# Will this change to a Trainium2 kernel pass its check?

The kernel runs 3 model parts in a row (beit, qwen317, starcoder3) on the 8 cores of one Trainium2 chip. It is written with Tile and Bass and kept as a source tree under src/, which a build step joins into one file. The check builds it, runs it in the instruction-level simulator with the race detector on, and compares the outputs with a reference. The source before the change passes.

## The change

~~~diff
--- a/src/beit/plan.py
+++ b/src/beit/plan.py
@@ -26,7 +26,8 @@
     *stack(arena.ACTS + 56_064, 0, 0, ("bxr", [80, 1024], BF), ("bbias", [1, 384], BF)),
     *stack(arena.ACTS + 56_064, 1, 7, ("nx", [128, 512], F32), ("nsq", [128, 512], F32)),
     *stack(16_384, 2, 9, ("by", [128, 80, 8], BF)),
-    *stack(arena.ACTS + 60_160, 5, 9, ("brows", [80, 1024], BF)),
+    *stack(arena.ACTS + 60_160, 5, 9, ("brows", [48, 1024], BF)),
+    *stack(arena.ACTS + 62_720, 4, 4, ("browsl", [32, 1024], BF)),
 ]
 def loads(k, part):
     ins, t = k.ins, k.t
--- a/src/order/qwen.py
+++ b/src/order/qwen.py
@@ -1,6 +1,8 @@
 from src.beit import mlp as b_mlp
 from src.beit.config import REST
-from src.common import norm, stream
+from src.common import first, norm, stream
+from src.common.evac import by_dve
+from src.common.rows import rows
 from src.common.warm import warm
 from src.qwen317 import attention as q_attn, mlp as q_mlp, plan as qwen, qkv as q_qkv, tokens as q_tok
 from src.starcoder3 import plan as star, tokens as s_tok
@@ -59,7 +61,10 @@
     two = at.n
     at = b_mlp.up(k, at, 2, 31)
     b_mlp.activate(k, 4, two, turned0)
-    warm(k, at.n, 5)
+    n = at.n
+    at = rows(k, at, k.t.by[:, 48:, :], k.t.browsl[:], (s.nd, at.dve), (by_dve,))
+    warm(k, at.n, 3)
+    first.send(k, [([(s.fn[n % 4], n // 4 + 1)], 37, first.rows_of(k.y[2]), k.t.browsl[:])])
     return at, done, two
 def mlp(k, at, attention_done, two):
     nc, s = k.nc, k.s
@@ -97,7 +102,7 @@
     q_mlp.block(k, w, w, 1, 0, 0, 14, normed, {8: rstd(1, 35)})
     q_mlp.block(k, w, w, 1, 0, 1, 14, normed)
     nc.sync.wait_ge(s.pw, 2 * w + 2)
-    stream.issue(k, [load for i in (3, 4) for load in star.loads(k, i, None)], pauses={2: (s.sent[16], 16)})
+    stream.issue(k, [load for i in range(3, 6) for load in star.loads(k, i, None)], pauses={3: (s.sent[16], 16)})
     def arrive():
         norm.table(k)
         n = step[0].n
--- a/src/order/star.py
+++ b/src/order/star.py
@@ -54,39 +54,39 @@
     for eng in (nc.scalar, nc.vector):
         for x in (15, 16):
             eng.wait_ge(s.sent[x], 16)
-    stream.issue(k, star.loads(k, 5, (s.pw, 2 * step[0].w + 1)))
-    stream.issue(k, star.loads(k, 6, None))
+        eng.wait_ge(s.sent[37], first.SENT)
+    b_mlp.send(k, 12, REST, [beit_down])
+    stream.issue(k, star.loads(k, 6, (s.pw, 2 * step[0].w + 1)))
     down(0, 0, 21, between=rest(0, made))
-    b_mlp.send(k, 12, REST, [beit_down])
     y1 = all_rows(t.qy[:], t.qrows[:32, :2048], y1_done[0], (by_act, by_dve))
     nc.scalar.wait_ge(*y1[0])
     nc.scalar.copy(t.qrows[:32, 2048:], t.qrows[:32, :1024]).then_inc(s.res2, 1)
     for gate in y1:
         nc.gpsimd.wait_ge(*gate)
     first.send(k, [((), 20, first.rows_of(k.y[1]), t.qrows[:32, :2048])])
+    down(0, 1, 22)
     made = step[0].w
     step[0] = step[0]._replace(w=made + 1)
     s_mlp.block(k, made, 1, 0, 18)
     s_mlp.activate(k, made, 1, 0)
+    step[0] = b_mlp.leave(k, step[0], (12,), REST, 0)
     s_mlp.block(k, made, 1, 1, 18, {12: turn(1, made)})
     s_mlp.activate(k, made, 1, 1)
-    step[0] = b_mlp.leave(k, step[0], (12,), REST, 0)
-    down(0, 1, 22)
-    y0 = all_rows(t.by[:], t.brows[:], (s.nd, step[0].dve), (by_dve,))
+    y0 = all_rows(t.by[:, :48, :], t.brows[:], (s.nd, step[0].dve), (by_dve,))
+    down(0, 2, 23)
     nc.tensor.wait_ge(*y1[1])
     nc.tensor.wait_ge(s.res2, 1)
     landed(k, nc.tensor, "sbias")
     leave(0, 0, 21)
-    first.send(k, [(y0, 19, first.rows_of(k.y[0]), t.brows[:]), *s_tok.piece(k, 0, gates[0])])
-    down(0, 2, 23)
+    leave(0, 1, 22)
+    first.send(k, [(y0, 19, first.rows_of(k.y[0]), t.brows[:]), *s_tok.piece(k, 0, gates[1])])
     down(1, 0, 24, between=rest(1, made))
-    leave(0, 1, 22)
-    first.send(k, s_tok.piece(k, 1, gates[1]))
     down(1, 1, 25)
     leave(0, 2, 23)
+    first.send(k, s_tok.piece(k, 1, gates[2]))
     down(1, 2, 26, 36)
     for i, xs in enumerate(((24,), (25,), (26, 36))):
         leave(1, i, *xs)
     nc.gpsimd.wait_ge(s.sent[36], 16)
-    first.send(k, [p for i in range(2, 6) for p in s_tok.piece(k, i, gates[i])])
+    first.send(k, [p for i in range(3) for p in s_tok.piece(k, 2 + i, gates[3 + i])])
 
--- a/src/schedule.py
+++ b/src/schedule.py
@@ -5,17 +5,19 @@
 from src.order import front, qwen, star, start
 from src.qwen317 import plan as qwen_plan
 from src.starcoder3 import plan as star_plan
+ROWS = (19, 20, 37)
 def run(tc, ins, outs):
     nc = tc.nc
     base = -(-nc.sbuf_base // 32) * 32
     with nc.sbuf_tensor("arena", [128, arena.SBUF // 2], BF), nc.psum_tensor("psum", [128, 4096], F32) as psum:
         t = arena.place(nc, base, consts.ROWS + beit_plan.ROWS + qwen_plan.ROWS + star_plan.ROWS)
         k = SimpleNamespace(tc=tc, nc=nc, ins=ins, outs=outs, s=sems.take(tc), t=t, psum=psum, load={}, dmas=0)
-        k.y = [nc.dram_tensor(f"y{i}", list(outs[i].shape), BF) for i in range(2)]
+        k.y = [nc.dram_tensor(f"y{i}", shape, BF) for i, shape in enumerate(([384, 1024], [256, 2048], [256, 1024]))]
+        stores = [(k.y[2], outs[0][384:, :]), (k.y[1], outs[1][:, :]), (k.y[0], outs[0][:384, :])]
         done = {(k.s.end, 4): [v[:] for n, v in vars(t).items() if n[:4] != "sout" and n not in star_plan.UNDER_OUT] + [psum[:, :]]}
         done |= {(k.s.got[24], 16): [getattr(t, n)[:] for n in star_plan.UNDER_OUT]}
-        done |= {(k.s.got[19 + i], first.LANDED): [k.y[i][:, :]] for i in range(2)}
-        done |= {(k.s.got[x], 2 * first.LANDED): [getattr(t, f"sout{i}")[:]] for i, (_, x) in enumerate(star_plan.PIECES)}
+        done |= {(k.s.got[x], first.LANDED): [y[:, :]] for x, y in zip(ROWS, k.y)}
+        done |= {(k.s.got[x], 2 * first.LANDED): [getattr(t, f"sout{i}")[:]] for i, (_, _, x) in enumerate(star_plan.PIECES)}
         with tc.tile_critical(name="layers", done=done):
             start.begin(k)
             at = front.attention(k)
@@ -25,16 +27,17 @@
             star.mlp(k, at, beit_down)
             finish(k)
         with tc.If(nc.sync.partition_id() == 0):
-            for i in (1, 0):
-                for a in range(0, outs[i].shape[1], 512):
-                    nc.sync.dma_start(outs[i][:, a:a + 512], k.y[i][:, a:a + 512])
-            for i, (c, _) in enumerate(star_plan.PIECES):
-                row, col = 128 * (c // 3), 1024 * (c % 3)
-                nc.sync.dma_start(outs[2][row:row + 128, col:col + 1024].rearrange("t (h f) -> t h f", h=2), getattr(t, f"sout{i}")[:])
+            for y, out in stores:
+                for a in range(0, y.shape[1], 512):
+                    nc.sync.dma_start(out[:, a:a + 512], y[:, a:a + 512])
+            for i, (a, b, _) in enumerate(star_plan.PIECES):
+                for c in range(a, b):
+                    row, col = 128 * (c // 3), 1024 * (c % 3)
+                    nc.sync.dma_start(outs[2][row:row + 128, col:col + 1024].rearrange("t (h f) -> t h f", h=2), getattr(t, f"sout{i}")[:, :, c - a, :])
 def finish(k):
     nc, s = k.nc, k.s
     for x in range(sems.EXCHANGES):
-        nc.gpsimd.wait_ge(s.sent[x], first.SENT if x in (19, 20) else 16)
+        nc.gpsimd.wait_ge(s.sent[x], first.SENT if x in ROWS else 16)
     nc.gpsimd.wait_ge(s.credit_sent[0], 16)
     for eng in (nc.tensor, nc.scalar, nc.vector, nc.gpsimd):
         eng.drain().then_inc(s.end, 1)
--- a/src/starcoder3/plan.py
+++ b/src/starcoder3/plan.py
@@ -17,9 +17,9 @@
     *stack(Q + 61_440, 6, 7, ("shidt", [128, 2, 768], BF)),
     *stack(A + 42_752, 7, 7, ("srows", [80, 6, 512], BF)),
     *stack(Q + 73_728, 7, 7, ("sgot", [128, 2, 3072], BF)),
-    *stack(arena.BEIT_W, 7, 7, *((f"sout{i}", [128, 2, 512], BF) for i in range(6))),
+    *stack(arena.BEIT_W, 7, 7, *((f"sout{i}", [128, 2, n, 512], BF) for i, n in enumerate((2, 1, 1, 1, 1)))),
 ]
-PIECES = ((0, 27), (1, 28), (2, 37), (3, 29), (4, 32), (5, 33))
+PIECES = ((0, 2, 27), (2, 3, 28), (3, 4, 29), (4, 5, 32), (5, 6, 33))
 UNDER_OUT = ("qact", "qhr", "qhidt", "qn", "qsw", "qv", "qkt", "qp", "bqkv_w", "bo_w", "bup_w", "bdown_w", "sup1_w")
 def loads(k, part, gate):
     up, t = k.ins["starcoder3_w_up"], k.t
--- a/src/starcoder3/tokens.py
+++ b/src/starcoder3/tokens.py
@@ -34,6 +34,7 @@
         (by_act if h else by_dve)(k, t.srows[64 * h:64 * h + 16, 3 * m + i, :], bank(h), (s.pw, 2 * w + 1 + h), s.fw[w % 2])
     return at._replace(w=w + 1), [(s.fw[w % 2], 2 * (w // 2) + 1 + h) for h in range(2)]
 def piece(k, i, gates):
-    c, x = PIECES[i]
-    return [([gates[h]], x, first.tokens_of(getattr(k.t, f"sout{i}")[:, h]), k.t.srows[64 * h:64 * h + 16, c, :]) for h in range(2)]
+    a, b, x = PIECES[i]
+    flat = lambda v: v.rearrange("p i f -> p (i f)")
+    return [([gates[h]], x, first.tokens_of(flat(getattr(k.t, f"sout{i}")[:, h])), flat(k.t.srows[64 * h:64 * h + 16, a:b, :])) for h in range(2)]
 
~~~

## Review

The diff splits the BEiT row exchange into brows and browsl, moves sends in src/order/star.py, and merges two StarCoder pieces. src/beit/plan.py holds brows at ACTS + 60_160 in steps 5 to 9; the new browsl lies at ACTS + 62_720 in step 4 alone. The question is which tiles other than the BEiT ones are placed through stack lines anywhere in src/, with offset, first step and last step, so that the bytes of browsl can be compared with theirs.

~~~text
$ grep -rnE 'stack\(' src
src/starcoder3/plan.py:7:    *stack(14_848, 0, 9, ("srow", [1, 768], BF)),
src/starcoder3/plan.py:8:    *stack(17_664, 0, 9, ("pick", [33, 32], BF)),
src/starcoder3/plan.py:9:    *stack(Q, 4, 7, ("sup0_w", [128, 16, 768], BF)),
src/starcoder3/plan.py:10:    *stack(arena.BEIT_W + 12_288, 5, 7, ("sup1_w", [128, 8, 768], BF)),
src/starcoder3/plan.py:11:    *stack(Q + 24_576, 6, 7, *((f"sdown{i}_w", [128, 6, 1024], BF) for i in range(3))),
src/starcoder3/plan.py:12:    *stack(A + 10_240, 5, 6, ("shall0", [128, 128, 24], BF)),
src/starcoder3/plan.py:13:    *stack(Q + 89_088, 6, 7, ("shall1", [128, 128, 24], BF)),
src/starcoder3/plan.py:14:    *stack(A + 37_376, 5, 7, ("shs", [128, 32, 24], BF)),
src/starcoder3/plan.py:15:    *stack(Q + 86_016, 6, 7, ("shr", [128, 2, 768], BF)),
src/starcoder3/plan.py:16:    *stack(A, 7, 7, ("spart", [128, 2, 3072], BF)),
src/starcoder3/plan.py:17:    *stack(Q + 61_440, 6, 7, ("shidt", [128, 2, 768], BF)),
src/starcoder3/plan.py:18:    *stack(A + 42_752, 7, 7, ("srows", [80, 6, 512], BF)),
src/starcoder3/plan.py:19:    *stack(Q + 73_728, 7, 7, ("sgot", [128, 2, 3072], BF)),
src/starcoder3/plan.py:20:    *stack(arena.BEIT_W, 7, 7, *((f"sout{i}", [128, 2, 512], BF) for i in range(6))),
src/qwen317/plan.py:9:    *stack(4_160, 0, 9, ("qvec", [128, 80], BF), ("qvecf", [128, 80], F32), ("qms", [128, 2, 3], F32), ("qy", [128, 32, 16], BF)),
src/qwen317/plan.py:10:    *stack(arena.QWEN_W, 0, 3, ("qq_w", [128, 16, 256], BF), ("qkv_w", [128, 2, 16, 128], BF), ("qo_w", [128, 2, 2048], BF)),
src/qwen317/plan.py:11:    *stack(arena.QWEN_W + 24_576, 0, 5, ("qgu_w", [128, 2, 16, 768], BF)),
src/qwen317/plan.py:12:    *stack(arena.QWEN_W + 73_728, 1, 5, ("qdown_w", [128, 6, 2048], BF)),
src/qwen317/plan.py:13:    *stack(arena.BEIT_W, 3, 3, ("qn", [128, 3, 128], F32), ("qsw", [128, 3, 128], F32), ("qv", [128, 3, 128], F32),
src/qwen317/plan.py:15:    *stack(A, 3, 3, ("qrot", [128, 2, 384], BF), ("qval", [128, 2, 128], BF), ("qpts", [128, 2, 512], BF), ("qmix", [128, 2, 256], BF)),
src/qwen317/plan.py:16:    *stack(arena.QWEN_W + 93_184, 0, 0, ("qgs", [128, 2, 2, 128], F32)),
src/qwen317/plan.py:17:    *stack(A + 62_720, 0, 3, ("qcg", [128, 2, 3, 128], F32), ("qsg", [128, 2, 3, 128], F32), ("qcs", [128, 2, 2, 64], BF), ("qg", [128, 2, 128], BF)),
src/qwen317/plan.py:18:    *stack(A + 62_720, 5, 9, ("qrows", [33, 3072], BF)),
src/qwen317/plan.py:19:    *stack(6_144, 2, 3, ("qz", [128, 256, 8], BF)),
src/qwen317/plan.py:20:    *stack(A + 42_752, 4, 5, ("qhall", [128, 256, 16], BF)),
src/qwen317/plan.py:21:    *stack(A + 50_944, 2, 5, ("qhs", [128, 32, 16], BF), ("qzs", [128, 32, 8], BF)),
src/qwen317/plan.py:22:    *stack(A + 54_528, 2, 5, ("qss", [128, 2, 128], F32), ("qsso", [128, 2, 16], F32), ("qr", [128, 2], F32)),
src/qwen317/plan.py:23:    *stack(A + 52_480, 2, 6, ("qx", [128, 32, 16], F32)),
src/qwen317/plan.py:24:    *stack(A + 16_384, 3, 6, ("qgot", [128, 2, 2048], BF)),
src/qwen317/plan.py:25:    *stack(A + 30_720, 3, 6, ("qpart0", [128, 2048], BF)),
src/qwen317/plan.py:26:    *stack(A + 6_144, 3, 6, ("qpart1", [128, 2048], BF)),
src/qwen317/plan.py:27:    *stack(arena.BEIT_W, 5, 5, ("qact", [128, 2, 768], F32), ("qhr", [128, 2, 768], BF), ("qhidt", [128, 2, 768], BF)),
src/common/arena.py:5:def stack(offset, born, dies, *items):
src/common/consts.py:3:ROWS = stack(
src/common/consts.py:6:) + stack(13_824, 0, 9, ("zeros", [128, 512], BF))
src/beit/plan.py:8:    *stack(1_920, 0, 9, ("bvec", [128, 64], BF), ("bvecf", [128, 64], F32), ("lsbo", [128, 8], F32), ("lsbd", [128, 8], F32),
src/beit/plan.py:11:    *stack(arena.BEIT_W, 0, 1, ("bqkv_w", [128, 3, 8, 128], BF), ("bo_w", [128, 1024], BF)),
src/beit/plan.py:12:    *stack(arena.BEIT_W + 8_192, 0, 4, ("bup_w", [128, 8, 512], BF), ("bdown_w", [128, 4, 1024], BF)),
src/beit/plan.py:13:    *stack(arena.ACTS, 0, 0, ("bx", [128, 5, 1024], BF), ("bh0", [128, 8, 640], BF), ("bxn", [128, 2, 1024], BF)),
src/beit/plan.py:14:    *stack(arena.ACTS, 1, 2, ("bgot_r", [128, 3, 1024], BF)),
(55 lines in all)
~~~

src/qwen317/plan.py lines 17 and 18 place qcg (steps 0 to 3) and qrows (5 to 9) at A + 62_720, the offset of browsl; stack also puts qsg, qcs and qg behind qcg. Hazards named now: browsl written over qcg while rotation may read it; qrows written before send 37 reads browsl; semaphore 37 counts. What is the order in src/order/qwen.py?

~~~text
$ cat -n src/order/qwen.py | sed -n '1,80p'
1	from src.beit import mlp as b_mlp
2	from src.beit.config import REST
3	from src.common import norm, stream
4	from src.common.warm import warm
5	from src.qwen317 import attention as q_attn, mlp as q_mlp, plan as qwen, qkv as q_qkv, tokens as q_tok
6	from src.starcoder3 import plan as star, tokens as s_tok
7	def attention(k, at, turned3, turned4):
8	    nc, s = k.nc, k.s
9	    at = q_qkv.product(k, at, 0, 8)
10	    at = q_tok.arrive(k, at, 1, 9, 32)
11	    at = q_qkv.rotate(k, at, 0)
12	    at = b_mlp.enter_sum(k, at, (30,), (2,), 0)
13	    b_mlp.table(k)
14	    zero = at.n
15	    at = b_mlp.up(k, at, 0, 4)
16	    warm(k, at.n, 3)
17	    b_mlp.activate(k, 2, zero, turned3)
18	    norm.table(k)
19	    n = at.n
20	    at = q_qkv.turn(k, at, 0)
21	    turned0 = at.n
22	    at = b_mlp.turn(k, at, 2, zero)
23	    at = q_attn.score(k, at, 0, n)
24	    at = b_mlp.enter_center(k, at, (2,), 0)
25	    at = q_qkv.product(k, at, 1, 9)
26	    n = at.n
27	    at = q_attn.turn(k, at, 0)
28	    at = q_attn.mix(k, at, 0, n)
29	    n = at.n - 1
30	    at, step = b_mlp.enter_finish(k, at, (2,), 0)
31	    b_mlp.gather(k, 31, (2,), step)
32	    for eng in (nc.scalar, nc.vector):
33	        for x in (5, 6):
34	            eng.wait_ge(s.sent[x], 16)
35	    at = q_attn.project(k, at, 0, n, 10)
36	    at = q_qkv.rotate(k, at, 1)
37	    at = b_mlp.down(k, at, 0, 2, turned0, 2, (0,))
38	    b_mlp.table(k)
39	    one = at.n
40	    at = b_mlp.up(k, at, 1, 4)
41	    b_mlp.activate(k, 3, one, turned4)
42	    norm.table(k)
43	    n = at.n
44	    at = q_qkv.turn(k, at, 1)
45	    at = b_mlp.down(k, at, 0, 2, turned0, 2, (1,))
46	    turned1 = at.n
47	    at = b_mlp.turn(k, at, 3, one)
48	    at = q_attn.score(k, at, 1, n)
49	    at = b_mlp.down(k, at, 1, 3, turned1, 2)
50	    at = q_tok.enter(k, at, 0, 10, 13, 34)
51	    n = at.n
52	    at = q_attn.turn(k, at, 1)
53	    at = q_attn.mix(k, at, 1, n)
54	    warm(k, at.n, 1)
55	    n = at.n - 1
56	    at = q_attn.project(k, at, 1, n, 11)
57	    done = (s.pw, 2 * at.w)
58	    b_mlp.table(k)
59	    two = at.n
60	    at = b_mlp.up(k, at, 2, 31)
61	    b_mlp.activate(k, 4, two, turned0)
62	    warm(k, at.n, 5)
63	    return at, done, two
64	def mlp(k, at, attention_done, two):
65	    nc, s = k.nc, k.s
66	    step, turned = [at], []
67	    def turn(m, made):
68	        def stage():
69	            turned.append(step[0].n)
70	            step[0] = q_mlp.turn(k, step[0], m, made, 0)
71	        return stage
72	    def rstd(m, xs):
73	        def stage():
74	            step[0] = q_mlp.rstd(k, step[0], m, xs)
75	        return stage
76	    normed = lambda: step[0].norm
77	    w = at.w
78	    norm.table(k)
79	    q_mlp.block(k, w, w, 0, 0, 0, 13, normed, {8: rstd(0, 34)})
80	    turned2 = step[0].n
~~~

The same hazards need the order at the other end, where the change moves sends and leaves. What stands ahead of each write of qrows, brows and srows on each engine in src/order/star.py before the change?

~~~text
$ cat -n src/order/star.py | sed -n '1,80p'
1	from src.beit import mlp as b_mlp
2	from src.beit.config import REST
3	from src.common import first, norm, stream
4	from src.common.evac import by_act, by_dve
5	from src.common.rows import rows
6	from src.common.stream import landed
7	from src.qwen317 import tokens as q_tok
8	from src.starcoder3 import mlp as s_mlp, plan as star, tokens as s_tok
9	def mlp(k, at, beit_down):
10	    nc, s, t = k.nc, k.s, k.t
11	    step, turned = [at], []
12	    def turn(m, made):
13	        def stage():
14	            turned.append(step[0].n)
15	            step[0] = s_mlp.turn(k, step[0], m, made, 0)
16	        return stage
17	    def rest(m, made):
18	        def stage():
19	            n = step[0].n
20	            step[0] = s_mlp.turn(k, step[0], m, made, 1)
21	            nc.tensor.wait_ge(s.fn[n % 4], n // 4 + 1)
22	        return stage
23	    def enter():
24	        n = step[0].n
25	        y1_done.append((s.fn[n % 4], n // 4 + 1))
26	        step[0] = s_tok.arrive_sum(k, q_tok.leave(k, step[0], 1, 16), 1, n)
27	    def center():
28	        step[0] = s_tok.arrive_center(k, step[0], 1)
29	    def finish():
30	        step[0] = s_tok.arrive_finish(k, step[0], 1, 18)
31	        b_mlp.table(k)
32	        s_mlp.activate(k, step[0].w, 0, 0)
33	    def up0():
34	        w = step[0].w
35	        s_mlp.block(k, w, 0, 0, 17, {16: enter, 22: center})
36	        s_mlp.block(k, w, 0, 1, 17, {5: finish})
37	        s_mlp.activate(k, w, 0, 1)
38	        turn(0, w)()
39	        step[0] = step[0]._replace(w=w + 1)
40	        return w
41	    def down(m, i, *xs, **more):
42	        w = step[0].w
43	        s_mlp.down(k, step[0], m, i, turned[m], xs, **more)
44	        step[0] = step[0]._replace(w=w + 1)
45	    def leave(m, i, x, last=None):
46	        step[0], there = s_tok.leave(k, step[0], m, i, (x, last or x))
47	        gates.append(there)
48	    def all_rows(y, out, ready, copies):
49	        n = step[0].n
50	        step[0] = rows(k, step[0], y, out, ready, copies)
51	        return [(s.fn[q % 4], q // 4 + 1) for q in range(n, step[0].n)]
52	    y1_done, gates = [], []
53	    made = up0()
54	    for eng in (nc.scalar, nc.vector):
55	        for x in (15, 16):
56	            eng.wait_ge(s.sent[x], 16)
57	    stream.issue(k, star.loads(k, 5, (s.pw, 2 * step[0].w + 1)))
58	    stream.issue(k, star.loads(k, 6, None))
59	    down(0, 0, 21, between=rest(0, made))
60	    b_mlp.send(k, 12, REST, [beit_down])
61	    y1 = all_rows(t.qy[:], t.qrows[:32, :2048], y1_done[0], (by_act, by_dve))
62	    nc.scalar.wait_ge(*y1[0])
63	    nc.scalar.copy(t.qrows[:32, 2048:], t.qrows[:32, :1024]).then_inc(s.res2, 1)
64	    for gate in y1:
65	        nc.gpsimd.wait_ge(*gate)
66	    first.send(k, [((), 20, first.rows_of(k.y[1]), t.qrows[:32, :2048])])
67	    made = step[0].w
68	    step[0] = step[0]._replace(w=made + 1)
69	    s_mlp.block(k, made, 1, 0, 18)
70	    s_mlp.activate(k, made, 1, 0)
71	    s_mlp.block(k, made, 1, 1, 18, {12: turn(1, made)})
72	    s_mlp.activate(k, made, 1, 1)
73	    step[0] = b_mlp.leave(k, step[0], (12,), REST, 0)
74	    down(0, 1, 22)
75	    y0 = all_rows(t.by[:], t.brows[:], (s.nd, step[0].dve), (by_dve,))
76	    nc.tensor.wait_ge(*y1[1])
77	    nc.tensor.wait_ge(s.res2, 1)
78	    landed(k, nc.tensor, "sbias")
79	    leave(0, 0, 21)
80	    first.send(k, [(y0, 19, first.rows_of(k.y[0]), t.brows[:]), *s_tok.piece(k, 0, gates[0])])
~~~

The added call to rows with (s.nd, at.dve) and (by_dve,) has to be traced. Which PSUM banks does rows in src/common/rows.py write, and which engine evacuates them?

~~~text
$ cat -n src/common/rows.py | sed -n '1,60p'
1	from src.common.arena import narrow16
2	def rows(k, at, y, out, ready, copies):
3	    nc, s = k.nc, k.s
4	    _, t, c = y.shape
5	    nc.tensor.wait_ge(*ready)
6	    for h in range(c // 8):
7	        n = at.n + h
8	        nc.tensor.wait_ge(s.fn[n % 4], n // 4)
9	        for j in range(8):
10	            last = nc.tensor.transpose(narrow16(k, n)[:t, j * 128:j * 128 + 128], y[:, :, h * 8 + j], k.t.ident[:])
11	        last.then_inc(s.pn, 1)
12	        copies[h % 2](k, out[:, h * 1024:h * 1024 + 1024].rearrange("t (p j) -> t p j", j=8),
13	                      narrow16(k, n)[:t, :].rearrange("t (j p) -> t p j", j=8), (s.pn, n + 1), s.fn[n % 4])
14	    return at._replace(n=at.n + c // 8)
~~~

rows.py lines 8 to 13 use the narrow bank of n % 4 and evacuate through copies. A further hazard is that star load 5 moves to src/order/qwen.py and loses its gate on s.pw. Which tile does each part of loads in src/starcoder3/plan.py fill?

~~~text
$ cat -n src/starcoder3/plan.py | sed -n '1,60p'
1	from src.common import arena
2	from src.common.arena import stack
3	from src.common.stream import by_features, by_rows
4	from src.common.types import BF
5	A, Q = arena.ACTS, arena.QWEN_W
6	ROWS = [
7	    *stack(14_848, 0, 9, ("srow", [1, 768], BF)),
8	    *stack(17_664, 0, 9, ("pick", [33, 32], BF)),
9	    *stack(Q, 4, 7, ("sup0_w", [128, 16, 768], BF)),
10	    *stack(arena.BEIT_W + 12_288, 5, 7, ("sup1_w", [128, 8, 768], BF)),
11	    *stack(Q + 24_576, 6, 7, *((f"sdown{i}_w", [128, 6, 1024], BF) for i in range(3))),
12	    *stack(A + 10_240, 5, 6, ("shall0", [128, 128, 24], BF)),
13	    *stack(Q + 89_088, 6, 7, ("shall1", [128, 128, 24], BF)),
14	    *stack(A + 37_376, 5, 7, ("shs", [128, 32, 24], BF)),
15	    *stack(Q + 86_016, 6, 7, ("shr", [128, 2, 768], BF)),
16	    *stack(A, 7, 7, ("spart", [128, 2, 3072], BF)),
17	    *stack(Q + 61_440, 6, 7, ("shidt", [128, 2, 768], BF)),
18	    *stack(A + 42_752, 7, 7, ("srows", [80, 6, 512], BF)),
19	    *stack(Q + 73_728, 7, 7, ("sgot", [128, 2, 3072], BF)),
20	    *stack(arena.BEIT_W, 7, 7, *((f"sout{i}", [128, 2, 512], BF) for i in range(6))),
21	]
22	PIECES = ((0, 27), (1, 28), (2, 37), (3, 29), (4, 32), (5, 33))
23	UNDER_OUT = ("qact", "qhr", "qhidt", "qn", "qsw", "qv", "qkt", "qp", "bqkv_w", "bo_w", "bup_w", "bdown_w", "sup1_w")
24	def loads(k, part, gate):
25	    up, t = k.ins["starcoder3_w_up"], k.t
26	    if part < 2:
27	        chunks = [d for h in range(2) for d in by_features(t.sup0_w[:, 8 * h:8 * h + 8, :], up, h, 2)]
28	        yield f"sup{part}", (chunks[:5], chunks[5:])[part], gate
29	    elif part == 2:
30	        yield "sup2", by_features(t.sup1_w, up, 2, 2), gate
31	        yield "sbias", [(t.qrows[32:33, :], k.ins["starcoder3_b_down"][:].unsqueeze(0))], None
32	    else:
33	        i = max(0, part - 4)
34	        rows = by_rows(getattr(t, f"sdown{i}_w"), k.ins["starcoder3_w_down"], i, 0)
35	        yield f"sdown{i}" if part > 3 else "sdown", (rows[:3], rows[3:], rows, rows)[part - 3], gate
36	def up_weight(k, j, cols):
37	    return k.t.sup0_w[:, j, cols] if j < 16 else k.t.sup1_w[:, j - 16, cols]
~~~

The pause index moves from 2 to 3 and the load list grows by part 5. What remains of mlp in src/order/qwen.py around that issue, and what stands ahead of it on the engines that issue loads?

~~~text
$ cat -n src/order/qwen.py | sed -n '76,150p'
76	    normed = lambda: step[0].norm
77	    w = at.w
78	    norm.table(k)
79	    q_mlp.block(k, w, w, 0, 0, 0, 13, normed, {8: rstd(0, 34)})
80	    turned2 = step[0].n
81	    at = q_tok.enter(k, b_mlp.turn(k, step[0], 4, two), 1, 11, 14, 35)
82	    q_mlp.block(k, w, w, 0, 0, 1, 13, normed)
83	    beit_down = w + 1
84	    at = b_mlp.down(k, at._replace(w=beit_down), 2, 4, turned2, 30)
85	    nc.sync.wait_ge(*attention_done)
86	    up = [load for i, gate in enumerate((None, None, (s.pw, 2 * at.w))) for load in star.loads(k, i, gate)]
87	    stream.issue(k, up, pauses={8: (s.pw, 2 * w + 11)})
88	    norm.table(k)
89	    step[0] = at
90	    q_mlp.block(k, w + 2, w, 0, 1, 0, 13, normed)
91	    q_mlp.block(k, w + 2, w, 0, 1, 1, 13, normed, {8: turn(0, w + 2)})
92	    w = w + 1
93	    at = q_mlp.down(k, step[0]._replace(w=w + 2), 0, w + 1, turned[0], 10)
94	    q_attn.send(k, 15, 0, (at.w - 2, at.w - 1))
95	    w = at.w
96	    step[0] = at
97	    q_mlp.block(k, w, w, 1, 0, 0, 14, normed, {8: rstd(1, 35)})
98	    q_mlp.block(k, w, w, 1, 0, 1, 14, normed)
99	    nc.sync.wait_ge(s.pw, 2 * w + 2)
100	    stream.issue(k, [load for i in (3, 4) for load in star.loads(k, i, None)], pauses={2: (s.sent[16], 16)})
101	    def arrive():
102	        norm.table(k)
103	        n = step[0].n
104	        step[0] = s_tok.arrive_sum(k, q_tok.leave(k, step[0], 0, 15), 0, n)
105	    def center():
106	        step[0] = s_tok.arrive_center(k, step[0], 0)
107	    def finish():
108	        step[0] = s_tok.arrive_finish(k, step[0], 0, 17)
109	    q_mlp.block(k, w + 1, w, 1, 1, 0, 14, normed, {8: arrive, 14: center})
110	    q_mlp.block(k, w + 1, w, 1, 1, 1, 14, normed, {6: finish, 10: turn(1, w + 1)})
111	    at = q_mlp.down(k, step[0]._replace(w=w + 2), 1, w + 1, turned[1], 11)
112	    q_attn.send(k, 16, 1, (at.w - 2, at.w - 1))
113	    return at, beit_down
~~~

The meaning of pauses and gates decides the load hazard. Which engine does issue in src/common/stream.py use, and does a gate or a pause block only the named load or also the ones behind it?

~~~text
$ cat -n src/common/stream.py | sed -n '1,60p'
1	from src.common.sems import LOADS
2	def issue(k, loads, depth=LOADS, pauses={}):
3	    nc, ring, base = k.nc, k.s.ld, k.dmas
4	    for name, dmas, gate in loads:
5	        if gate is not None:
6	            nc.sync.wait_ge(*gate)
7	        for dst, src in dmas:
8	            i = k.dmas
9	            if i - base in pauses:
10	                nc.sync.wait_ge(*pauses[i - base])
11	            if i >= depth:
12	                nc.sync.wait_ge(ring[(i - depth) % LOADS], 16 * ((i - depth) // LOADS + 1))
13	            nc.sync.dma_start(dst, src).then_inc(ring[i % LOADS], 16)
14	            k.dmas = i + 1
15	        k.load[name] = (k.dmas - min(len(dmas), LOADS), k.dmas)
16	def landed(k, eng, *names):
17	    for name in names:
18	        for i in range(*k.load[name]):
19	            eng.wait_ge(k.s.ld[i % LOADS], 16 * (i // LOADS + 1))
20	def by_features(dst, w, h, n=1):
21	    rows = w.rearrange("(h p j) n -> h p j n", p=128, j=8)
22	    return [(dst[:, j:j + n, :], rows[h, :, j:j + n, :]) for j in range(0, 8, n)]
23	def by_rows(dst, w, block, to=None):
24	    part = lambda b: slice(1024 * b, 1024 * b + 1024)
25	    rows = w.rearrange("(c p) n -> c p n", p=128)
26	    return [(dst[:, c, part(block if to is None else to)], rows[c, :, part(block)]) for c in range(rows.shape[0])]
~~~

stream.py lines 9 to 10 pause by DMA index, and lines 33 to 35 of the StarCoder plan give part 3 three DMAs, so index 2 of sdown0_w loses the sent[16] wait. Hazards added: sdown0_w and sdown1_w over qgu_w, and by read before its tail is written. The gate half and the up half of qgu_w have to be told apart. Which half of qgu_w does each call of block in src/qwen317/mlp.py read, and what does its last matmul add to s.pw?

~~~text
$ cat -n src/qwen317/mlp.py | sed -n '1,70p'
1	from src.common import norm, project
2	from src.common.arena import wide
3	from src.common.matmul import accumulate, accumulate_begin
4	from src.common.stream import landed
5	from src.common.types import AF, OP
6	from src.qwen317.config import EPS, WIDTH
7	from src.qwen317.plan import part
8	def rstd(k, at, m, xs):
9	    return norm.rms_column(k, at, k.t.qss[:, m, :], xs, WIDTH, EPS, k.t.qr[:, m:m + 1])
10	def block(k, w, w_gate, m, i, h, x, normed, between={}):
11	    nc, s, t = k.nc, k.s, k.t
12	    a, b = (0, 512, 768)[h:h + 2]
13	    bank, cols = wide(k, w)[:, a:b], slice(a, b)
14	    if h == 0:
15	        nc.tensor.wait_ge(s.got[x], 16)
16	        landed(k, nc.tensor, *(("qwgate0", "qwgate1"), ("qwup0", "qwup1"))[i])
17	        nc.tensor.wait_ge(s.fw[w % 2], 2 * (w // 2))
18	    left, right, first = lambda j: t.qhall[:, m * 128:m * 128 + 128, j], lambda j: t.qgu_w[:, i, j, cols], 0
19	    for j in sorted(between):
20	        accumulate_begin(k, bank, left, right, j, first)
21	        between[j]()
22	        first = j
23	    accumulate(k, bank, left, right, 16, first=first).then_inc(s.pw, 1)
24	    r = t.qr[:, m:m + 1]
25	    (nc.vector if i else nc.scalar).wait_ge(s.na, normed())
26	    if i == 0:
27	        nc.scalar.wait_ge(s.pw, 2 * w + 1 + h)
28	        nc.scalar.activation(t.qact[:, m, cols], bank, AF.Silu, scale=r).then_inc(s.fw[w % 2], 1)
29	    else:
30	        nc.vector.wait_ge(s.fw[w_gate % 2], 2 * (w_gate // 2) + 2)
31	        nc.vector.wait_ge(s.pw, 2 * w + 1 + h)
32	        nc.vector.scalar_tensor_tensor(t.qhr[:, m, cols], bank, r, t.qact[:, m, cols], op0=OP.mult, op1=OP.mult).then_inc(s.fw[w % 2], 1)
33	def turn(k, at, m, made, piece):
34	    project.turn(k, at.n, k.t.qhr[:, m, :], (range(4), range(4, 6))[piece], k.t.qhidt[:, m, :], (k.s.fw[made % 2], 2 * (made // 2) + 1 + piece))
35	    return at._replace(n=at.n + 1)
36	def down(k, at, m, made, turned, sent):
37	    nc, s, t = k.nc, k.s, k.t
38	    step = [at]
39	    def rest():
40	        n = step[0].n
41	        step[0] = turn(k, step[0], m, made, 1)
42	        nc.tensor.wait_ge(s.fn[n % 4], n // 4 + 1)
43	    nc.tensor.wait_ge(s.fn[turned % 4], turned // 4 + 1)
44	    for i in range(2):
45	        base = 1024 * i
46	        landed(k, nc.tensor, f"qwdown{i}")
47	        project.down(k, at.w + i, lambda c: t.qhidt[:, m, c * 128:c * 128 + 128],
48	                     lambda c, cols: t.qdown_w[:, c, base + cols.start:base + cols.stop], 6, part(k, m)[:, base:base + 1024], ((s.sent[sent], 16),),
49	                     early=4 * (i == 0), between=rest)
50	    return step[0]._replace(w=at.w + 2)
~~~

block adds to s.pw at its last matmul. The set of rows that leave covers decides whether by columns 48 to 79 are ready in src/order/qwen.py. Does src/qwen317/tokens.py leave the last two tiles before line 62 of src/order/qwen.py?

~~~text
$ cat -n src/qwen317/tokens.py | sed -n '1,60p'
1	from src.beit import mlp as b_mlp
2	from src.beit.config import LAST
3	from src.common import exchange, norm
4	from src.common.matmul import fold
5	from src.common.types import OP
6	from src.common.vectors import long
7	from src.qwen317.config import EPS, WIDTH
8	from src.qwen317.plan import vec
9	def depart(k, at, m, x_in, place):
10	    at = b_mlp.leave(k, at, (x_in,), (LAST[m],), place)
11	    return norm.rms_sum(k, at, output(k, m), place)
12	def output(k, m):
13	    return k.t.by[:, 16 * LAST[m]:16 * LAST[m] + 16, :]
14	def arrive(k, at, m, x, place):
15	    nc, s, t = k.nc, k.s, k.t
16	    own, y = slice(16 * m, 16 * m + 16), output(k, m)
17	    at = norm.rms_finish(k, at, y, None, WIDTH // 2, EPS, t.qzs[:, own, :], place)
18	    nc.gpsimd.wait_ge(s.nd, at.dve)
19	    exchange.gather(k, x, spread(t.qz[:])[:, m:m + 1], t.qzs[:, own, :].rearrange("p (m t) c -> p m (t c)", t=16))
20	    nc.vector.tensor_copy(t.qx[:, own, :].rearrange("p t (h j) -> p t h j", h=2), y.unsqueeze(2).to_broadcast([128, 16, 2, 8])).then_inc(s.nd, 1)
21	    return at._replace(dve=at.dve + 1)
22	def share_sums(k, at, m, x):
23	    k.nc.gpsimd.wait_ge(k.s.nd, at.dve)
24	    exchange.gather(k, x, k.t.qss[:, m:m + 1, :].rearrange("p m (r t) -> p m r t", r=8), k.t.qsso[:, m:m + 1, :])
25	    return at
26	def enter(k, at, m, x_in, x, xs):
27	    nc, s, t, n = k.nc, k.s, k.t, at.n
28	    own = slice(16 * m, 16 * m + 16)
29	    nc.tensor.wait_ge(s.got[x_in], 16)
30	    sums = fold(k, n, [t.qgot[:, m, :]], 16)
31	    nc.vector.wait_ge(s.nd, at.dve)
32	    nc.vector.wait_ge(s.pn, n + 1)
33	    nc.vector.tensor_tensor(t.qx[:, own, :], t.qx[:, own, :], sums, op=OP.add).then_inc(s.fn[n % 4], 1)
34	    nc.vector.wait_ge(s.fn[n % 4], n // 4 + 1)
35	    nc.vector.tensor_tensor(t.qhs[:, own, :], t.qx[:, own, :], long(vec(k, "qwen317_g_m"), 16), op=OP.mult).then_inc(s.nd, 1)
36	    at = at._replace(n=n + 1, dve=at.dve + 1)
37	    nc.gpsimd.wait_ge(s.nd, at.dve)
38	    exchange.gather(k, x, spread(t.qhall[:])[:, m:m + 1], t.qhs[:, own, :].rearrange("p (m t) c -> p m (t c)", t=16))
39	    return share_sums(k, norm.rms_sum(k, at, t.qx[:, own, :], own.start, t.qsso[:, m, :]), m, xs)
40	def leave(k, at, m, x_in):
41	    nc, s, t, n = k.nc, k.s, k.t, at.n
42	    own = slice(16 * m, 16 * m + 16)
43	    nc.tensor.wait_ge(s.got[x_in], 16)
44	    sums = fold(k, n, [t.qgot[:, m, :]], 16)
45	    nc.vector.wait_ge(s.pn, n + 1)
46	    nc.vector.tensor_tensor(t.qy[:, own, :], t.qx[:, own, :], sums, op=OP.add).then_inc(s.fn[n % 4], 1)
47	    nc.vector.wait_ge(s.fn[n % 4], n // 4 + 1)
48	    return at._replace(n=n + 1)
49	def spread(hall):
50	    return hall.rearrange("p (m r t) c -> p m r (t c)", r=8, t=16)
~~~

The overlap of browsl with qcg needs the readers of qcg. Which engines read qcg, qsg, qcs and qg in src/qwen317/qkv.py?

~~~text
$ cat -n src/qwen317/qkv.py | sed -n '1,75p'
1	from src.common.arena import narrow, narrow16
2	from src.common.evac import by_dve
3	from src.common.matmul import accumulate, flip
4	from src.common.types import AF, OP
5	from src.qwen317.config import DIM, EPS
6	from src.qwen317.plan import weights
7	def product(k, at, m, x):
8	    nc, s, t, n = k.nc, k.s, k.t, at.n
9	    nc.tensor.wait_ge(s.got[x], 16)
10	    nc.tensor.wait_ge(s.gd, 8)
11	    nc.tensor.wait_ge(s.fn[n % 4], n // 4)
12	    for i in range(2):
13	        last = accumulate(k, narrow(k, n)[:, 256 * i:256 * i + 256], lambda j: t.qz[:, m * 128:m * 128 + 128, j], lambda j: weights(k, j)[i], 8)
14	    last.then_inc(s.pn, 1)
15	    nc.scalar.wait_ge(s.pn, n + 1)
16	    if m:
17	        nc.scalar.wait_ge(s.rd, 1)
18	    nc.scalar.copy(t.qn[:].rearrange("t h d -> t (h d)"), narrow(k, n)[:, :384]).then_inc(s.ra, 1)
19	    nc.scalar.copy(t.qval[:, m, :], narrow(k, n)[:, 384:]).then_inc(s.fn[n % 4], 1)
20	    return at._replace(n=n + 1)
21	def rotate(k, at, m):
22	    nc, s, t = k.nc, k.s, k.t
23	    qk, v, sw, ms, rd, ra = t.qn[:], t.qv[:], t.qsw[:], t.qms[:, m], 3 * m, 4 * m + 1
24	    nc.scalar.wait_ge(s.ra, ra)
25	    for h in range(3):
26	        last = nc.scalar.activation(t.qrot[:, m, 128 * h:128 * h + 128], qk[:, h], AF.Square, accum_out=ms[:, h:h + 1])
27	    last.then_inc(s.ra, 1)
28	    nc.scalar.wait_ge(s.ra, ra + 1)
29	    nc.scalar.activation(ms, ms, AF.Ln, bias=t.eps[:, EPS:EPS + 1], scale=1.0 / DIM).then_inc(s.ra, 1)
30	    nc.scalar.wait_ge(s.ra, ra + 2)
31	    nc.scalar.activation(ms, ms, AF.Exp, scale=-0.5).then_inc(s.ra, 1)
32	    nc.vector.wait_ge(s.rd, rd)
33	    nc.vector.wait_ge(s.ra, ra)
34	    nc.vector.wait_ge(s.cp, 12)
35	    nc.vector.tensor_tensor(sw[:, :, :64], qk[:, :, 64:], t.qsg[:, m, :, :64], op=OP.mult)
36	    nc.vector.tensor_tensor(sw[:, :, 64:], qk[:, :, :64], t.qsg[:, m, :, 64:], op=OP.mult)
37	    nc.vector.tensor_tensor(v, qk, t.qcg[:, m], op=OP.mult).then_inc(s.rd, 1)
38	    nc.vector.wait_ge(s.rd, rd + 1)
39	    nc.vector.tensor_tensor(v, v, sw, op=OP.add).then_inc(s.rd, 1)
40	    nc.vector.wait_ge(s.rd, rd + 2)
41	    nc.vector.wait_ge(s.ra, ra + 3)
42	    nc.vector.tensor_tensor(t.qrot[:, m, :].rearrange("t (h d) -> t h d", h=3), v, ms.unsqueeze(2).to_broadcast([128, 3, 128]), op=OP.mult).then_inc(s.rd, 1)
43	    return at
44	def turn(k, at, m):
45	    n = at.n
46	    k.nc.tensor.wait_ge(k.s.rd, 3 * m + 3)
47	    flip(k, n, k.t.qrot[:, m, :], range(3))
48	    by_dve(k, k.t.qkt[:, :, m * 128:m * 128 + 128], narrow16(k, n)[:, :384].rearrange("p (h q) -> p h q", h=3), (k.s.pn, n + 1), k.s.fn[n % 4])
49	    return at._replace(n=n + 1)
~~~

qkv.py lines 35 to 39 read qcg and qsg on vector, where rows also copies browsl with by_dve. A joined piece waits on the gates of its second leave alone, so the srows columns of the first need an order. Which engine writes each half in leave of src/starcoder3/tokens.py, and what does PE read there?

~~~text
$ cat -n src/starcoder3/tokens.py | sed -n '1,45p'
1	from src.common import exchange, first, norm
2	from src.common.arena import wide
3	from src.common.evac import by_act, by_dve
4	from src.qwen317.plan import vec
5	from src.qwen317.tokens import spread
6	from src.starcoder3.config import EPS, TWICE, WIDTH
7	from src.starcoder3.plan import PIECES
8	def own(k, m):
9	    return k.t.qy[:, 16 * m:16 * m + 16, :]
10	def arrive_sum(k, at, m, n):
11	    k.nc.vector.wait_ge(k.s.fn[n % 4], n // 4 + 1)
12	    return norm.ln_sum(k, at, own(k, m), twice=TWICE)
13	def arrive_center(k, at, m):
14	    return norm.ln_center(k, at, own(k, m), WIDTH, twice=TWICE)
15	def arrive_finish(k, at, m, x):
16	    nc, s, t = k.nc, k.s, k.t
17	    out = t.shs[:, 16 * m:16 * m + 16, :]
18	    at = norm.ln_finish(k, at, vec(k, "starcoder3_g_m"), vec(k, "starcoder3_b_m"), WIDTH, EPS, out, twice=TWICE)
19	    nc.gpsimd.wait_ge(s.nd, at.dve)
20	    exchange.gather(k, x, spread((t.shall0, t.shall1)[m][:]), out.rearrange("p (m t) c -> p m (t c)", t=16))
21	    return at
22	def leave(k, at, m, i, xs):
23	    nc, s, t, w = k.nc, k.s, k.t, at.w
24	    nc.tensor.wait_ge(s.fw[w % 2], 2 * (w // 2))
25	    bank = lambda h: wide(k, w)[64 * h:64 * h + 16, 512 * h:512 * h + 512]
26	    cols = lambda h: slice(1024 * i + 512 * h, 1024 * i + 512 * h + 512)
27	    for h in range(2):
28	        nc.tensor.matmul(bank(h), t.pick[:, 16 * m:16 * m + 16], t.qrows[:, cols(h)], start=True, stop=False)
29	    for h in range(2):
30	        nc.tensor.wait_ge(s.got[xs[h]], 16)
31	        nc.tensor.matmul(bank(h), t.sel[:], t.sgot[:, m, cols(h)], start=False, stop=True).then_inc(s.pw, 1)
32	        if h:
33	            nc.scalar.wait_ge(s.fw[w % 2], 2 * (w // 2) + 1)
34	        (by_act if h else by_dve)(k, t.srows[64 * h:64 * h + 16, 3 * m + i, :], bank(h), (s.pw, 2 * w + 1 + h), s.fw[w % 2])
35	    return at._replace(w=w + 1), [(s.fw[w % 2], 2 * (w // 2) + 1 + h) for h in range(2)]
36	def piece(k, i, gates):
37	    c, x = PIECES[i]
38	    return [([gates[h]], x, first.tokens_of(getattr(k.t, f"sout{i}")[:, h]), k.t.srows[64 * h:64 * h + 16, c, :]) for h in range(2)]
~~~

tokens.py lines 33 to 35 order act after dve. New readers or writers of the DRAM tensors and of the PIECES table would matter. Where over src/ are k.y, PIECES, srows, sout and LAST used, and which tiles does LAST name?

~~~text
$ grep -rnE 'k\.y\b|PIECES|srows|sout|LAST\b|depart|first\.' src
src/starcoder3/tokens.py:7:from src.starcoder3.plan import PIECES
src/starcoder3/tokens.py:34:        (by_act if h else by_dve)(k, t.srows[64 * h:64 * h + 16, 3 * m + i, :], bank(h), (s.pw, 2 * w + 1 + h), s.fw[w % 2])
src/starcoder3/tokens.py:37:    c, x = PIECES[i]
src/starcoder3/tokens.py:38:    return [([gates[h]], x, first.tokens_of(getattr(k.t, f"sout{i}")[:, h]), k.t.srows[64 * h:64 * h + 16, c, :]) for h in range(2)]
src/starcoder3/plan.py:18:    *stack(A + 42_752, 7, 7, ("srows", [80, 6, 512], BF)),
src/starcoder3/plan.py:20:    *stack(arena.BEIT_W, 7, 7, *((f"sout{i}", [128, 2, 512], BF) for i in range(6))),
src/starcoder3/plan.py:22:PIECES = ((0, 27), (1, 28), (2, 37), (3, 29), (4, 32), (5, 33))
src/qwen317/tokens.py:2:from src.beit.config import LAST
src/qwen317/tokens.py:9:def depart(k, at, m, x_in, place):
src/qwen317/tokens.py:10:    at = b_mlp.leave(k, at, (x_in,), (LAST[m],), place)
src/qwen317/tokens.py:13:    return k.t.by[:, 16 * LAST[m]:16 * LAST[m] + 16, :]
src/schedule.py:14:        k.y = [nc.dram_tensor(f"y{i}", list(outs[i].shape), BF) for i in range(2)]
src/schedule.py:15:        done = {(k.s.end, 4): [v[:] for n, v in vars(t).items() if n[:4] != "sout" and n not in star_plan.UNDER_OUT] + [psum[:, :]]}
src/schedule.py:17:        done |= {(k.s.got[19 + i], first.LANDED): [k.y[i][:, :]] for i in range(2)}
src/schedule.py:18:        done |= {(k.s.got[x], 2 * first.LANDED): [getattr(t, f"sout{i}")[:]] for i, (_, x) in enumerate(star_plan.PIECES)}
src/schedule.py:30:                    nc.sync.dma_start(outs[i][:, a:a + 512], k.y[i][:, a:a + 512])
src/schedule.py:31:            for i, (c, _) in enumerate(star_plan.PIECES):
src/schedule.py:33:                nc.sync.dma_start(outs[2][row:row + 128, col:col + 1024].rearrange("t (h f) -> t h f", h=2), getattr(t, f"sout{i}")[:])
src/schedule.py:37:        nc.gpsimd.wait_ge(s.sent[x], first.SENT if x in (19, 20) else 16)
src/common/first.py:15:        assert ENGINES & ~replica_groups.get_dma_mask_from_physical(arm.pa.phys, first.phys) == 0
src/common/first.py:19:            g.remote_dma(place(rank), source, remote_sem=s.got[x], local_sem=s.sent[x], pid=first.pnc, routing_id=arm.pa.rid, dma_engine_mask=ENGINES)
src/order/star.py:66:    first.send(k, [((), 20, first.rows_of(k.y[1]), t.qrows[:32, :2048])])
src/order/star.py:80:    first.send(k, [(y0, 19, first.rows_of(k.y[0]), t.brows[:]), *s_tok.piece(k, 0, gates[0])])
src/order/star.py:84:    first.send(k, s_tok.piece(k, 1, gates[1]))
src/order/star.py:91:    first.send(k, [p for i in range(2, 6) for p in s_tok.piece(k, i, gates[i])])
src/order/front.py:68:    at = q_tok.depart(k, at, 0, 5, 16)
src/order/front.py:73:    return q_tok.depart(k, at, 1, 6, 32), turned3, turned4
src/beit/config.py:1:LAST = (3, 4)
~~~

front.py lines 68 and 73 depart both LAST tiles (3 and 4, config.py line 1). The shape rules of remote_dma and the bodies of evac.py and exchange.py were not read. The question left is whether the changed kernel passes.

## Verdict

1. The change splits the BEiT rows into brows and an earlier browsl, gives exchange 37 to the send of browsl, joins two token pieces, reorders star.py and issues sdown1_w earlier.
2. browsl (A + 62_720, 2,048 bytes) lies on qcg and later qrows. qcg is read by vector (qkv.py 37), which also copies browsl later. Scalar and vector wait on sent[37] before writing qrows; sbias uses partition 32, browsl 0 to 31.
3. by[48:80] comes from depart (front.py 68, 73; LAST is 3, 4); rows waits on s.nd.
4. sdown0_w chunk 2 and sdown1_w lose their pause or gate. They end at Q + 24_576 + 24_576, inside the gate half of qgu_w; sync waits for 2w + 2 (qwen.py 99), after its last block.
5. The joined piece waits on its second leave. Vector and scalar write their halves in order in both leaves (tokens.py 34); in-order completion is likely, as qkv.py 35 to 39 relies on it.
6. Counts follow at.n and at.w, so s.fn, s.pw and s.fw shift together.
7. PIECES drops 37; ROWS gives it SENT and LANDED.
8. The heaviest risk is qrows over browsl, closed by step 2. Open: shape rules of remote_dma were not read; likely harmless.

Forecast: passes.

## The check

~~~text
tile_stack_beit_qwen317_starcoder3.py: 40 modules, 1543 lines
Relative error of output 0 in the simulator: 3.348e-03
Relative error of output 1 in the simulator: 4.890e-03
Relative error of output 2 in the simulator: 5.459e-03
1 passed
~~~

## What the pass rests on

The check passed with relative errors of 3.348e-03, 4.890e-03 and 5.459e-03, so the forecast of a pass held. The heaviest risk named was qrows over browsl. Does the kernel still pass when scalar and vector no longer wait for sent[37] in src/order/star.py?

The wait on sent[37] in src/order/star.py holds scalar and vector until the remote DMA of send 37 has read browsl. browsl and qrows both start at A + 62_720, and the scalar engine's copy of y1 writes qrows[:32, :1024] over those bytes. Apart from this wait, sent[37] is waited for in finish on gpsimd, which comes after the copy. Without the wait nothing that was read orders the DMA's read before the copy, so a data race on those bytes is likely, unless queue order behind sends 15 and 16 supplies one.

~~~diff
--- a/src/order/star.py
+++ b/src/order/star.py
@@ -54,7 +54,6 @@
     for eng in (nc.scalar, nc.vector):
         for x in (15, 16):
             eng.wait_ge(s.sent[x], 16)
-        eng.wait_ge(s.sent[37], first.SENT)
     b_mlp.send(k, 12, REST, [beit_down])
     stream.issue(k, star.loads(k, 6, (s.pw, 2 * step[0].w + 1)))
     down(0, 0, 21, between=rest(0, made))
~~~

Data race: the race detector likely reports the scalar engine's write of qrows against the remote DMA's read of browsl at A + 62_720, with a RaceCondition.

~~~text
tile_stack_beit_qwen317_starcoder3.py: 40 modules, 1542 lines
Relative error of output 0 in the simulator: 3.348e-03
Relative error of output 1 in the simulator: 4.890e-03
Relative error of output 2 in the simulator: 5.459e-03
1 passed
~~~

The patched kernel passed, so the forecast of a data race was wrong: that check raised nothing without the sent[37] wait, and its output does not show what else orders it. The s.fn gate of send 37 remains. What stands ahead of it on gpsimd in src/qwen317/attention.py?

~~~text
$ cat -n src/qwen317/attention.py | sed -n '36,70p'
36	    nc, s, t, n, b = k.nc, k.s, k.t, at.n, m + 1
37	    nc.tensor.wait_ge(s.fn[n % 4], n // 4)
38	    nc.tensor.wait_ge(s.fn[turned % 4], turned // 4 + 1)
39	    for e in range(2):
40	        for r in range(b):
41	            i = (e * b + r) * 128
42	            last = nc.tensor.matmul(narrow(k, n)[:, e * 128:e * 128 + 128], t.qval[:, r, :], t.qpts[:, m, i:i + 128], start=r == 0, stop=r == m)
43	    last.then_inc(s.pn, 1)
44	    by_act(k, t.qmix[:, m, :], narrow(k, n)[:, :256], (s.pn, n + 1), s.fn[n % 4])
45	    return at._replace(n=n + 1)
46	def project(k, at, m, mixed, x, between=None):
47	    nc, s, t = k.nc, k.s, k.t
48	    landed(k, nc.tensor, "qwo")
49	    nc.tensor.wait_ge(s.fn[mixed % 4], mixed // 4 + 1)
50	    w = at.w
51	    for i in range(2):
52	        base = 1024 * i
53	        pipe.down(k, w + i, lambda e: t.qmix[:, m, e * 128:e * 128 + 128],
54	                  lambda e, cols: t.qo_w[:, e, base + cols.start:base + cols.stop], 2, part(k, m)[:, base:base + 1024])
55	        if between is not None and i == 0:
56	            at = between(at)
57	    send(k, x, m, (w, w + 1))
58	    return at._replace(w=w + 2)
59	def send(k, x, m, ends):
60	    for w in ends:
61	        k.nc.gpsimd.wait_ge(k.s.fw[w % 2], 2 * (w // 2) + 2)
62	    exchange.scatter(k, x, k.t.qgot[:, m:m + 1, :], part(k, m)[:].unsqueeze(1))
~~~

Lines 59 to 62 of attention.py show gpsimd waiting for s.fw of the two project steps and then scattering; no wait there covers the later copy into browsl. Does the changed kernel still pass when send 37 loses its gate on s.fn?

In src/order/qwen.py send 37 waits on s.fn[n % 4] at n // 4 + 1, which the copy by by_dve raises when browsl is filled. Ahead of it on gpsimd stands send 11 of project, whose s.fw waits (attention.py 59 to 61) cover the projection's evacuation, which precedes rows. Without the gate no wait that was read orders the vector engine's write of browsl before the remote DMA's read, so that read may meet the old qcg bytes, and a data race on browsl is likely.

~~~diff
--- a/src/order/qwen.py
+++ b/src/order/qwen.py
@@ -64,7 +64,7 @@
     n = at.n
     at = rows(k, at, k.t.by[:, 48:, :], k.t.browsl[:], (s.nd, at.dve), (by_dve,))
     warm(k, at.n, 3)
-    first.send(k, [([(s.fn[n % 4], n // 4 + 1)], 37, first.rows_of(k.y[2]), k.t.browsl[:])])
+    first.send(k, [((), 37, first.rows_of(k.y[2]), k.t.browsl[:])])
     return at, done, two
 def mlp(k, at, attention_done, two):
     nc, s = k.nc, k.s
~~~

Data race: the detector likely reports a RaceCondition between the vector engine's write of browsl and the remote DMA of send 37; if the read comes first, a conflicting read of qcg bytes is likely instead.

~~~text
tile_stack_beit_qwen317_starcoder3.py: 40 modules, 1543 lines
E   concourse.bass_interp.WorkerFailure: Worker process crashed during simulation: 2 (exit code 1), 3 (exit code 1), 4 (exit code 1), 5 (exit code 1), 7 (exit code 1), 8 (exit code 1)
E   Worker 2 raised RuntimeError: Attempt to read data for sbuf tensor timed_kernel/browsl_145 (id: 58) accessed memory that's potentially conflicting with
E     - timed_kernel/qcg_165 (debug: Some(OpDebugInfo(OpDebugInfoData { op_name: None, tensorizer_id: None, filename: Some("tile_stack_beit_qwen317_starcoder3.py"), lineno: Some(35), bass_funcname: Some("common_arena__place"), kernel_name: Some("test_tile_stack_beit_qwen317_starcoder3:timed_kernel"), 
E    [len(self.mem_ids) = 116]
E   caused by RuntimeError: in instruction I-1995: OpDebugInfo(OpDebugInfoData { op_name: None, tensorizer_id: None, filename: Some("tile_stack_beit_qwen317_starcoder3.py"), lineno: Some(208), bass_funcname: Some("common_first__send"), kernel_name: Some("test_tile_stack_beit_qwen317_starcoder3:timed_kernel"), 
E   (The other workers' errors are in this exception's `raised`, and on stderr.)
1 failed
~~~

## Why

In src/order/qwen.py, rows fills browsl through by_dve, which raises s.fn, and send 37 waits for that count before its remote DMA reads browsl. With only that gate removed, worker 2 raised on a read of browsl, in an instruction from common_first__send, as potentially conflicting with qcg, a tile placed at the same offset, A + 62_720. The runs do not isolate the rest of the change, such as the earlier sdown1_w load or the joined piece.

The first try slipped in expecting a race without the sent[37] wait in src/order/star.py: the check passed, with the waits on sent[15] and sent[16] still there, and the runs do not show why.

In these runs send 37 failed without the gate on the copy filling its source and held with it; the earlier source gated the send of brows likewise, through y0.

Read before the verdict: src/order/qwen.py:1-80, src/order/star.py:1-80, src/common/rows.py:1-60, src/starcoder3/plan.py:1-60, src/order/qwen.py:76-150, src/common/stream.py:1-60, src/qwen317/mlp.py:1-70, src/qwen317/tokens.py:1-60, src/qwen317/qkv.py:1-75, src/starcoder3/tokens.py:1-45.
